# Will this change to a Trainium2 kernel pass its check?

The kernel runs 3 model parts in a row (gemma1b, dsv2, olmo1) on the 8 cores of one Trainium2 chip. It is written with Tile and Bass and kept as a source tree under src/, which a build step joins into one file. The check builds it, runs it in the instruction-level simulator with the race detector on, and compares the outputs with a reference. The source before the change passes.

## The change

~~~diff
--- a/src/common/lanes.py
+++ b/src/common/lanes.py
@@ -9,7 +9,8 @@
     def done(self, inst):
         inst.then_inc(self.sem, 1)
         self.count += 1
-        return Mark(self.sem, self.count)
+        self.last = Mark(self.sem, self.count)
+        return self.last
     def wait(self, *marks):
         want = {}
         for m in flat(marks):
--- a/src/common/stream.py
+++ b/src/common/stream.py
@@ -1,4 +1,6 @@
 from src.common.lanes import Mark
+def tiles(dram, k0, k1, p=128):
+    return dram[p * k0 : p * k1, :].rearrange("(k p) c -> p k c", p=p)
 class Stream:
     def __init__(self, k, depth=16):
         self.k, self.depth, self.count = k, depth, 0
--- a/src/dsv2/fold.py
+++ b/src/dsv2/fold.py
@@ -13,7 +13,7 @@
         sb.put("fold", [128, 384], F32, "D", LAST - 1536)
     dest, raw, n = sb[f"d_{what}"], sb[f"d_{what}_raw"], {"wkv": 192, "wq": 384}[what]
     temp = sb["fold"][:, 0:n]
-    dve.wait(k.m[f"d_{what}_raw"], k.m["gains1"], k.m.get("folded"))
+    dve.wait(k.m.get(f"d_{what}_raw"), k.m.get(("loaded", f"d_{what}_raw")), k.m["gains1"], k.m.get("folded"))
     if j < 7:
         a = ts(dve, temp, raw[:, j + 9, :], g[:, j + 9 : j + 10], ALU.mult)
         dve.wait(a)
@@ -24,7 +24,7 @@
             a = ts(dve, out, src, g[:, j : j + 1], ALU.mult)
     k.m["folded"] = k.m[f"d_{what}"] = a
 def fold_lift(k):
-    k.dve.wait(k.m["d_lift_raw"], k.m["gains1"])
+    k.dve.wait(k.m["loaded", "d_lift"], k.m["gains1"])
     for j in range(4):
         k.m["d_lift"] = ts(k.dve, k.sb["d_lift"][:, j, :], k.sb["d_lift"][:, j, :], k.g["d_c"][:, j : j + 1], ALU.mult)
 def turn_tables(k, bank):
--- a/src/dsv2/inputs.py
+++ b/src/dsv2/inputs.py
@@ -1,32 +1,31 @@
 import concourse.bass as bass
 from src.common.consts import Batch
 from src.common.kit import BF
+from src.common.stream import tiles
 from src.dsv2.config import FF, HIDDEN, PAD
 def load_small(k):
     batch = Batch(k, k.pool, "dsv2_small")
     for name in ("cos", "sin"):
         batch.load(k.sb.tiny(f"d_{name}", [128, 2, 32], BF)[:], k.ins[f"dsv2_{name}"].rearrange("(i p) c -> p i c", p=128))
     k.m["dsv2_small"] = batch.mark()
-def _tiles(k, name):
-    return k.ins[f"dsv2_{name}"].rearrange("(k p) c -> p k c", p=128)
 def load_kv(k, after=()):
-    kv, raw = _tiles(k, "w_kv"), k.sb["d_wkv_raw"]
+    kv, raw = tiles(k.ins["dsv2_w_kv"], 0, 16), k.sb["d_wkv_raw"]
     k.m["d_wkv_raw"] = [k.stream.load(raw[:, :, 0:128], kv[:, :, bass.ds((k.sp_pid // 2) * 128, 128)], after),
                         k.stream.load(raw[:, :, 128:192], kv[:, :, 512:576])]
-def load_queries(k, after=()):
-    k.m["d_wq_raw"] = k.stream.load(k.sb["d_wq_raw"][:], _tiles(k, "w_q"), after)
-    k.m["d_lift_raw"] = k.stream.load(k.sb["d_lift"][:], _tiles(k, "w_lift"))
-def load_wo(k, after=()):
-    k.m["d_wo"] = k.stream.load(k.sb["d_wo"][:], _tiles(k, "w_o"), after)
-def load_up(k, name, part, after):
-    out, tiles = k.sb[f"d_{name}"][:, 0 : 16 * FF].rearrange("p (k c) -> p k c", k=16), slice(8 * part, 8 * part + 8)
-    k.m.setdefault(f"d_{name}", []).append(k.stream.load(out[:, tiles, :], _tiles(k, f"w_{name}")[:, tiles, :], after))
+def load_tiles(k, name, k0, k1, after=()):
+    out = {"w_q": "d_wq_raw", "w_lift": "d_lift", "w_o": "d_wo"}[name]
+    k.m.setdefault(("loaded", out), []).append(k.stream.load(k.sb[out][:, k0:k1, :], tiles(k.ins[f"dsv2_{name}"], k0, k1), after))
+def load_up(k, name, k0, k1, after):
+    out = k.sb[f"d_{name}"][:, FF * k0 : FF * k1].rearrange("p (k c) -> p k c", c=FF)
+    k.m.setdefault(f"d_{name}", []).append(k.stream.load(out, tiles(k.ins[f"dsv2_w_{name}"], k0, k1), after))
 def pad(k, after):
     k.pool.wait(after)
     for name in ("d_gate", "d_up"):
         k.m["d_pad"] = k.pool.done(k.nc.gpsimd.memset(k.sb[name][:, 16 * FF : 16 * FF + PAD], 0.0))
-def load_down(k, after):
-    down, n = k.ins["dsv2_w_down"], HIDDEN[-1][1]
-    k.m["d_down"] = [k.stream.load(k.sb["d_down"][:, 0:5, :], down[0:640, :].rearrange("(k p) c -> p k c", p=128), after),
-                     k.stream.load(k.sb["d_down"][0:n, 5, :], down[640:684, :])]
+def load_down(k, k0, k1, after):
+    down, n, full = k.ins["dsv2_w_down"], HIDDEN[-1][1], min(k1, 5)
+    if k0 < full:
+        k.m.setdefault("d_down", []).append(k.stream.load(k.sb["d_down"][:, k0:full, :], tiles(down, k0, full), after))
+    if k1 == 6:
+        k.m.setdefault("d_down", []).append(k.stream.load(k.sb["d_down"][0:n, 5, :], down[640:684, :], after))
 
--- a/src/dsv2/mlp.py
+++ b/src/dsv2/mlp.py
@@ -25,6 +25,24 @@
     a = k.banks.free[bank] = tt(k.dve, sb["d_b"][0:size, slot, 0:n], k.banks.acc(bank, size, n), sb["r2"][0:size, c0 : c0 + n], ALU.mult)
     k.dve.wait(a, k.m["d_a free", slot])
     k.m["d_s free", slot] = k.m["d_hid", g, j] = tt(k.dve, sb["d_hid"][0:size, j, c0 : c0 + n], sb["d_s"][0:size, slot, 0:n], sb["d_b"][0:size, slot, 0:n], ALU.mult)
+def down_first(k, i, half, bank, on_act):
+    sb, (c0, n) = k.sb, GROUPS[0]
+    y = k.banks.acc(bank, 128, 4 * n).rearrange("p (s t) -> p s t", s=4)
+    k.pe.wait(k.m["d_down"], k.banks.free[bank])
+    for s in range(4):
+        m = 2 * (4 * half + s) + i
+        for j, (_, size) in enumerate(HIDDEN):
+            k.pe.wait(k.m["d_hid", 0, j])
+            t = mm(k, y[:, s, :], sb["d_down"][0:size, j, 128 * m : 128 * m + 128], sb["d_hid"][0:size, j, c0 : c0 + n], j == 0, j == 5,
+                   mark=j == 5)
+    lane, src = k.act if on_act else k.dve, sb["d_y_src0"]
+    lane.wait(t)
+    out = src[:, 4 * half : 4 * half + 4, i, :]
+    k.banks.free[bank] = act_copy(k, out, y) if on_act else copy(k.dve, out, y)
+    k.m["d_y part", half] = k.banks.free[bank]
+    if half:
+        k.m["d_y", 0, i] = k.exchange.scatter(sb["d_y_dst0"][:, :, i, :], src[:, :, i, :], "R p S t -> S p R t",
+                                              after=[k.m["d_y part", 0], k.m["d_y part", 1]])
 def down_tile(k, g, i, s, bank, on_act):
     sb, (c0, n) = k.sb, GROUPS[g]
     src, dst, m = sb[f"d_y_src{g}"], sb[f"d_y_dst{g}"], 2 * s + i
--- a/src/dsv2/out.py
+++ b/src/dsv2/out.py
@@ -5,7 +5,7 @@
 from src.dsv2.config import YT
 def w_o(k, banks, h):
     sb = k.sb
-    k.pe.wait(k.m["d_mix", h], k.m["d_wo"])
+    k.pe.wait(k.m["d_mix", h], k.m["loaded", "d_wo"])
     for m in (0, 1):
         k.pe.wait(k.banks.free[banks[m]] if h == 0 else None)
         for r in range(8):
--- a/src/gemma1b/inputs.py
+++ b/src/gemma1b/inputs.py
@@ -1,6 +1,7 @@
 import numpy as np
 import concourse.bass as bass
 from src.common.consts import NEVER, Batch, inline
+from src.common.stream import tiles
 from src.gemma1b.config import FF, HIDDEN, KT, PAD, WINDOW
 def masks():
     out = []
@@ -8,38 +9,36 @@
         gap = np.arange(p, 384, 2)[:, None] - np.arange(384)[None, :]
         out.append(np.where((gap >= 0) & (gap < WINDOW), 0.0, NEVER))
     return np.stack(out, axis=1)
-def _tiles(k, name):
-    return k.ins[f"gemma1b_{name}"].rearrange("(k p) c -> p k c", p=128)
 def load_x(k):
     x, cols = k.ins["gemma1b_x"].rearrange("(i p) d -> p i d", p=128), [slice(384 * i, 384 * i + 384) for i in range(3)]
     k.m["x"] = [k.stream.load(k.sb["x_tok"][:, :, c], x[:, :, c]) for c in cols]
+    k.m["cos"] = [k.stream.load(k.sb[name][:], k.ins[f"gemma1b_{name}"].rearrange("(i p) d -> p i d", p=128)) for name in ("cos", "sin")]
 def load_qkv(k):
     for name, cols in (("w_k", slice(0, 256)), ("w_q", slice(512, 768)), ("w_v", slice(256, 512))):
-        k.m[name] = k.stream.load(k.sb["w_qkv"][:, :, cols], _tiles(k, name))
+        k.m[name] = k.stream.load(k.sb["w_qkv"][:, :, cols], tiles(k.ins[f"gemma1b_{name}"], 0, KT))
 def load_out(k):
     rows, x48 = k.ins["gemma1b_x"], k.sb["x48"]
     k.m["x48"] = [k.stream.load(x48[0:32, :], rows[bass.ds(k.sp_pid * 32, 32), :]), k.stream.load(x48[32:48, :], rows[bass.ds(k.sp_pid * 16 + 256, 16), :])]
-    k.m["w_o"] = k.stream.load(k.sb["w_o"][:], _tiles(k, "w_o"))
-def hidden(k, name):
-    return k.sb[name][:, 0 : KT * FF].rearrange("p (k c) -> p k c", k=KT)
-def load_mlp(k, name, after=()):
-    if name != "w_down":
-        k.m[name] = k.stream.load(hidden(k, name), _tiles(k, name), after)
-        return
+    k.m["w_o"] = k.stream.load(k.sb["w_o"][:], tiles(k.ins["gemma1b_w_o"], 0, 8))
+def load_up(k, name, k0, k1, after=()):
+    out = k.sb[name][:, FF * k0 : FF * k1].rearrange("p (k c) -> p k c", c=FF)
+    k.m.setdefault(name, []).append(k.stream.load(out, tiles(k.ins[f"gemma1b_{name}"], k0, k1), after))
+def load_down(k, k0, k1, after=()):
     down, n = k.ins["gemma1b_w_down"], HIDDEN[-1][1]
-    k.m["w_down"] = [k.stream.load(k.sb["w_down"][:, 0:6, :], down[0:768, :].rearrange("(k p) c -> p k c", p=128), after),
-                     k.stream.load(k.sb["w_down"][0:n, 6, :], down[768:864, :])]
+    full = min(k1, 6)
+    if k0 < full:
+        k.m.setdefault("w_down", []).append(k.stream.load(k.sb["w_down"][:, k0:full, :], tiles(down, k0, full), after))
+    if k1 == 7:
+        k.m.setdefault("w_down", []).append(k.stream.load(k.sb["w_down"][0:n, 6, :], down[768:864, :], after))
 def pad(k):
     for name in ("w_gate", "w_up"):
         k.m["pad"] = k.pool.done(k.nc.gpsimd.memset(k.sb[name][:, KT * FF : KT * FF + PAD], 0.0))
 def load_small(k):
     sb = k.sb
-    a, c = Batch(k, k.act, "gemma_cos"), Batch(k, k.act, "gemma_own")
-    for name in ("cos", "sin"):
-        a.load(sb[name][:], k.ins[f"gemma1b_{name}"].rearrange("(i p) d -> p i d", p=128))
+    a, c = Batch(k, k.act, "gemma_gains"), Batch(k, k.act, "gemma_own")
     for i, name in enumerate(("g_kn", "g_qn")):
         a.load(sb["head_gains"][0:1, 256 * i : 256 * i + 256], k.ins[f"gemma1b_{name}"].rearrange("(a c) -> a c", a=1))
-    k.m["cos"] = a.mark()
+    k.m["g_n"] = a.mark()
     own, mask = bass.ds(k.act_pid % 2, 1), inline(k, "gemma_mask", masks())
     for name in ("cos", "sin"):
         src, t = k.ins[f"gemma1b_{name}"].rearrange("(i two) d -> i two d", two=2), sb[f"{name}_q"]
--- a/src/gemma1b/mlp.py
+++ b/src/gemma1b/mlp.py
@@ -31,6 +31,7 @@
     lane.wait(t)
     e = k.banks.free[bank] = act_copy(k, out, y) if on_act else copy(k.dve, out, y)
     k.m.setdefault(("y parts", g), []).append(e)
+    k.m[f"y{g} parts"] = k.pe.last
     if m % 3 == 2:
         part = slice(m - 2, m + 1)
         k.m["y", g, m // 3] = k.exchange.scatter(dst[:, :, part, :], src[:, :, part, :], "R p S k t -> S p R k t", after=k.m["y parts", g])
--- a/src/gemma1b/tables.py
+++ b/src/gemma1b/tables.py
@@ -1,7 +1,7 @@
 from src.common.kit import ALU
 from src.common.ops import mm, tt
 def spread_gains(k, bank):
-    k.pe.wait(k.m["cos"], k.m["ones"], k.banks.free[bank])
+    k.pe.wait(k.m["g_n"], k.m["ones"], k.banks.free[bank])
     k.m["head gains"] = mm(k, k.banks.acc(bank, 128, 512), k.sb["ones"][0:1, :], k.sb["head_gains"][0:1, :], True, True, mark=True)
 def build(k, what, bank, part=None):
     sb, dve = k.sb, k.dve
--- a/src/olmo1/attend.py
+++ b/src/olmo1/attend.py
@@ -47,7 +47,7 @@
     k.m["o_new v"] = k.banks.free[new_bank] = tt(k.dve, sb["o_qxk"][:], sb["o_vT"][:], w, ALU.mult)
 def mix(k, first, last, bank):
     sb, out = k.sb, k.banks.acc(bank, 128, PAIRS)
-    k.pe.wait(k.m["o_pT"], k.m["o_v", 0], k.m["o_v", 1], k.m["o_v", 2], k.banks.free[bank] if first == 0 else None)
+    k.pe.wait(k.m["o_pT"], k.m["o_v"], k.banks.free[bank] if first == 0 else None)
     for pair in range(first, last):
         v = sb["o_v0"][:, pair, :] if pair < 64 else sb["o_v1"][:, pair - 64, :]
         t = mm(k, out[:, pair : pair + 1], v, sb["o_pT"][:, pair : pair + 1], True, True, mark=pair == last - 1)
--- a/src/olmo1/inputs.py
+++ b/src/olmo1/inputs.py
@@ -1,13 +1,15 @@
+from src.common.stream import tiles
 from src.olmo1.config import CHUNK
 def load_keys(k, chunk, after):
     h, b = divmod(CHUNK * chunk, 48)
     k.m["keys", chunk] = k.stream.load(k.sb["o_keys"][:, chunk % 2], k.ins["olmo1_k_past"][b : b + CHUNK, h, :, :].rearrange("b s e -> s b e"), after)
-def load_projection(k, i, after):
-    name = "qkv"[i]
-    k.m["o_w raw", i] = k.stream.load(k.sb["o_w"][:, :, 256 * i : 256 * i + 256], k.ins[f"olmo1_w_{name}"].rearrange("(k p) c -> p k c", p=128), after)
+def load_projection(k, i, k0, k1, after):
+    out, name = k.sb["o_w"][:, k0:k1, 256 * i : 256 * i + 256], "qkv"[i]
+    k.m.setdefault(("o_w", i), []).append(k.stream.load(out, tiles(k.ins[f"olmo1_w_{name}"], k0, k1), after))
 def load_values(k, part, after):
-    h, b0, b1, out = ((0, 0, 48, k.sb["o_v0"][:, 0:48, :]), (1, 0, 16, k.sb["o_v0"][:, 48:64, :]), (1, 16, 48, k.sb["o_v1"][:]))[part]
-    k.m["o_v", part] = k.stream.load(out, k.ins["olmo1_v_past"][b0:b1, h, :, :].rearrange("b s e -> s b e"), after)
+    h, b = divmod(CHUNK * part, 48)
+    out = k.sb["o_v0"][:, CHUNK * part : CHUNK * part + CHUNK, :] if part < 4 else k.sb["o_v1"][:, CHUNK * (part - 4) : CHUNK * (part - 3), :]
+    k.m.setdefault("o_v", []).append(k.stream.load(out, k.ins["olmo1_v_past"][b : b + CHUNK, h, :, :].rearrange("b s e -> s b e"), after))
 def load_wo(k, after):
-    k.m["o_wo"] = k.stream.load(k.sb["o_wo"][:], k.ins["olmo1_w_o"].rearrange("(k p) c -> p k c", p=128), after)
+    k.m["o_wo"] = k.stream.load(k.sb["o_wo"][:], tiles(k.ins["olmo1_w_o"], 0, 16), after)
 
--- a/src/olmo1/plan.py
+++ b/src/olmo1/plan.py
@@ -5,7 +5,8 @@
     at = row("C", 0, ("o_v0", [128, 64, 128], BF), ("y1T", [128, 8, 2, 48], BF), ("o_c", [128, 16, 48], BF), ("o_sq", [128, 16, 48], BF),
              ("o_mix", [128, 8, 2, 48], BF))
     assert at <= 22656
-    row("C", 22656, ("o_keys", [128, 2, 16, 128], BF))
+    row("C", 0, ("o_keys", [128, 2, 16, 128], BF))
+    row("D", 30208, ("o_cg", [128, 16, 48], BF))
     at = row("D", 32768, ("o_v1", [128, 32, 128], BF), ("o_qk", [128, 4, 48], BF), ("o_vT", [128, 96], F32), ("o_q", [128, 96], BF),
              ("o_qxk", [128, 96], F32), ("o_s", [128, 96], F32))
     assert at <= 43712
--- a/src/olmo1/project.py
+++ b/src/olmo1/project.py
@@ -1,5 +1,5 @@
 from src.common.kit import ALU, BF, F32
-from src.common.norms import column_sums, over_tiles, squares
+from src.common.norms import column_sums, over_tiles, over_tokens, squares
 from src.common.ops import copy, mm, rsqrt, stt, ts, tt
 def prepare(k):
     sb, dve = k.sb, k.dve
@@ -9,11 +9,6 @@
     dve.wait(a)
     k.m["o_rot"] = stt(dve, sb.tiny("o_rot", [128, 128], BF)[:], k.c["swap128"], k.g["sin"], temp[:], ALU.mult, ALU.add)
     k.m["ones_f"] = k.pool.done(k.nc.gpsimd.memset(sb.tiny("ones_f", [128, 1], F32)[:], 1.0))
-def fold(k, i):
-    k.dve.wait(k.m["o_w raw", i], k.m["gains1"])
-    for j in range(16):
-        w = k.sb["o_w"][:, j, 256 * i : 256 * i + 256]
-        k.m["o_w", i] = ts(k.dve, w, w, k.g["o_a"][:, j : j + 1], ALU.mult)
 def send(k):
     k.m["y1T"] = k.exchange.gather(k.sb["y1T"][:], k.sb["y1b"][:, :, 0:48], "R p m t -> S p R m t", after=[k.m["y1b", 0, 0], k.m["y1b", 0, 1]])
 def center(k, bank):
@@ -21,13 +16,15 @@
     mean, t = column_sums(k, bank, [y[:, j, :] for j in range(16)], sb["over2048"][:], [k.m["y1T"], k.m["over2048"]])
     k.dve.wait(k.m["y1T"], t)
     k.m["o_c"] = k.banks.free[bank] = tt(k.dve, sb["o_c"][:], y, over_tiles(mean, 16), ALU.subtract)
+    k.dve.wait(k.m["o_c"])
+    k.m["o_cg"] = tt(k.dve, sb["o_cg"][:], sb["o_c"][:], over_tokens(k.g["o_a"], 48), ALU.mult)
     k.m["o_sq"] = squares(k, sb["o_c"][:], k.m["o_c"], sb["o_sq"][:])
 def project(k, i, bank):
     out = k.banks.acc(bank, 128, 288).rearrange("p (t b) -> p t b", t=6)
-    k.pe.wait(k.m["o_c"], k.m["o_w", i], k.banks.free[bank] if i == 0 else None)
+    k.pe.wait(k.m["o_cg"], k.m["o_w", i], k.banks.free[bank] if i == 0 else None)
     for part in (2 * i, 2 * i + 1):
         for j in range(16):
-            k.m["o_qkv"] = mm(k, out[:, part, :], k.sb["o_w"][:, j, 128 * part : 128 * part + 128], k.sb["o_c"][:, j, :], j == 0, j == 15, mark=j == 15)
+            k.m["o_qkv"] = mm(k, out[:, part, :], k.sb["o_w"][:, j, 128 * part : 128 * part + 128], k.sb["o_cg"][:, j, :], j == 0, j == 15, mark=j == 15)
 def token_scales(k, bank):
     sb = k.sb
     scale = sb.tiny("o_scale", [128, 48], F32)
--- a/src/schedule.py
+++ b/src/schedule.py
@@ -19,8 +19,8 @@
     act_tables.use(k, "exp")
     inputs.load_qkv(k)
     inputs.load_out(k)
-    inputs.load_mlp(k, "w_gate")
-    inputs.load_mlp(k, "w_up")
+    for k0 in (0, 3, 6):
+        inputs.load_up(k, "w_gate", k0, k0 + 3)
     inputs.pad(k)
     consts.load_second(k)
     d_inputs.load_small(k)
@@ -28,35 +28,37 @@
     consts.turn_gains(k, 0, 7)
     turn_x.turn_tile(k, 0)
     turn_x.turn_tile(k, 1)
-    tables.spread_gains(k, 7)
     for kt in range(2, 9):
         turn_x.turn_tile(k, kt)
         qkv.keys(k, kt - 2)
-        if kt in (3, 5, 7, 8):
-            tables.build(k, "k", 7, (3, 5, 7, 8).index(kt))
-        if kt in (4, 6, 8):
-            turn_x.token_squares(k, (4, 6, 8).index(kt))
+        if kt in (3, 5):
+            turn_x.token_squares(k, (3, 5).index(kt))
+    turn_x.token_squares(k, 2)
     qkv.keys(k, 7)
     qkv.keys(k, 8)
     turn_x.token_scales(k)
     qkv.project(k, "q", 0)
+    tables.spread_gains(k, 1)
+    tables.build(k, "k", 1)
     qkv.rotate(k, "k", 0, 0)
     qkv.project(k, "q", 1)
     qkv.rotate(k, "k", 1, 1)
     qkv.turn_rotated(k, "k", 0, 0)
-    tables.build(k, "q", 7)
+    tables.build(k, "q", 1)
     qkv.project(k, "v", 0)
     qkv.rotate(k, "k", 2, 0)
     qkv.turn_rotated(k, "k", 1, 1)
     qkv.rotate(k, "q", 0, 1)
     qkv.values(k, 0)
     qkv.project(k, "v", 1)
+    inputs.load_up(k, "w_up", 0, 3, k.pe.last)
     qkv.turn_rotated(k, "k", 2, 0)
     qkv.rotate(k, "q", 1, 0)
     qkv.turn_rotated(k, "q", 0, 1)
     attend.scores(k, 0, 2)
     qkv.values(k, 1)
     qkv.project(k, "v", 2)
+    inputs.load_up(k, "w_up", 3, 6, k.pe.last)
     qkv.turn_rotated(k, "q", 1, 0)
     attend.scores(k, 1, 3)
     qkv.values(k, 2)
@@ -65,35 +67,41 @@
     attend.turn_probs(k, 1, 5)
     attend.mix(k, 7)
 def gemma1b_out(k):
-    inputs.load_mlp(k, "w_down", k.m["mix"].ready)
-    d_inputs.load_kv(k, [k.m["kr", "q", 1], k.m["xo"]])
     consts.turn_gains(k, 1, 6)
     fold.turn_tables(k, 7)
+    inputs.load_up(k, "w_up", 6, 9, k.m["mix"])
+    inputs.load_down(k, 0, 3)
     out.w_o(k, 0)
     out.residual(k, 0, 1, 0)
-    d_inputs.load_queries(k, k.m["hT", 0].ready)
     out.residual(k, 1, 6, 0)
     act_tables.use(k, "gelu")
 def gemma1b_mlp(k):
     done = [k.m["x1", 1], k.m["y_attn"]]
-    d_inputs.load_wo(k)
-    for name in ("gate", "up"):
-        for part in (0, 1):
-            d_inputs.load_up(k, name, part, done)
+    paced = (
+        lambda after: (inputs.load_down(k, 3, 7, after),),
+        lambda after: (d_inputs.load_kv(k, [after, k.m["kr", "q", 1], k.m["xo"]]),),
+        lambda after: (d_inputs.load_tiles(k, "w_q", 0, 8, after),),
+        lambda after: (d_inputs.load_tiles(k, "w_q", 8, 16, after),),
+        lambda after: (d_inputs.load_tiles(k, "w_lift", 0, 4, after),),
+        lambda after: (d_inputs.load_tiles(k, "w_o", 0, 16, after),),
+        lambda after: (d_inputs.load_up(k, "gate", 0, 4, [after, *done]),),
+    )
     d_inputs.pad(k, done)
     for j in range(7):
+        paced[j](k.pe.last if j else k.m["hT", 0])
         mlp.up_tile(k, 0, j, ((2, 3)[j % 2], (4, 5)[j % 2]))
-        for i in {1: (0, 1), 2: (2, 3), 3: (4, 5), 4: (6, 7), 5: (8,)}.get(j, ()):
+        for i in {3: (0, 1, 2), 4: (3, 4, 5), 5: (6, 7, 8)}.get(j, ()):
             fold.fold_tile(k, "wkv", i)
-    fold.fold_tile(k, "wq", 0)
     for m in range(9):
         mlp.down_tile(k, 0, m, (6, 7, 0, 1)[m % 4], m % 2 == 1)
-        if m < 8:
-            fold.fold_tile(k, "wq", m + 1)
+        fold.fold_tile(k, "wq", m)
+        if m in (0, 3):
+            d_inputs.load_up(k, "gate", 4 + 4 * (m == 3), 8 + 4 * (m == 3), k.pe.last)
     fold.fold_lift(k)
     for j in range(3):
         mlp.up_tile(k, 1, j, ((2, 3)[j % 2], (4, 5)[j % 2]))
     act_tables.use(k, "exp")
+    d_inputs.load_up(k, "gate", 12, 16, k.m["y", 0, 2])
     finish.finish(k, 0, 1, 6)
     finish.hand_over(k, 7)
     act_tables.use(k, "gelu")
@@ -107,14 +115,14 @@
             o_inputs.load_keys(k, n // 2 + 2, k.m["keys read", n // 2])
 def dsv2_attention(k):
     k.m["kT free"] = [k.m["hid", 1, 6]]
-    for chunk in (0, 1):
-        o_inputs.load_keys(k, chunk, [k.m["folded"]])
     project.latents(k, 0)
     for part, bank in ((2, 1), (0, 2), (1, 3)):
         project.query_tile(k, part, bank)
     project.rotate_queries(k, 4)
     for m in range(9):
         mlp.down_tile(k, 1, m, (5, 6, 7)[m % 3], m % 2 == 1)
+    for k0 in (0, 4, 8, 12):
+        d_inputs.load_up(k, "up", k0, k0 + 4, k.m["kvT"])
     lift.latent_squares(k)
     lift.keys(k, 0, 0)
     lift.keys(k, 1, 1)
@@ -126,75 +134,81 @@
     lift.scale_keys(k, 1, 1)
     d_attend.scores(k, 0, 6)
     d_attend.scores(k, 1, 7)
-    turn_keys(k, 0, 1)
+    finish.finish(k, 1, 4, 5)
     for h in (0, 1):
         d_attend.turn_probs(k, h, h)
         d_attend.mix(k, h, 2 + h)
-    turn_keys(k, 2, 3)
-    finish.finish(k, 1, 0, 1)
     finish.rows(k, 0, (6, 7))
     finish.rows(k, 1, (0, 1))
+    d_inputs.load_down(k, 0, 2, [k.m["folded"], k.m["d_mix", 1]])
     d_out.w_o(k, (2, 3), 0)
     d_out.w_o(k, (2, 3), 1)
     d_out.residual(k, 0, 2)
     d_out.residual(k, 1, 3)
     d_out.send_sums(k, 6)
-    turn_keys(k, 4, 5, 6, 7)
     o_project.prepare(k)
 def dsv2_mlp_first(k):
+    d_inputs.load_down(k, 2, 4, k.m["xg", 1])
+    d_inputs.load_down(k, 4, 6, ())
+    o_w_free = [k.m["y", 1, 2].read, k.m["y0_rows", 1].read, k.m["y1 parts"]]
+    for k0 in (0, 8):
+        o_inputs.load_projection(k, 0, k0, k0 + 8, o_w_free)
     d_out.token_scales(k, 5)
     act_tables.use(k, "silu")
     for j in range(6):
         d_mlp.gate(k, 0, j, j % 2)
         d_mlp.up(k, 0, j, 2 + j % 2)
-        if j < 4:
-            turn_keys(k, 8 + j)
-    d_inputs.load_down(k, k.m["keys read", 5])
-    for i in (0, 1):
-        for s in range(8):
-            d_mlp.down_tile(k, 0, i, s, 4 + s % 4, s % 2 == 1)
+    for i in (0, 1):
+        for half in (0, 1):
+            d_mlp.down_first(k, i, half, 4 + 2 * i + half, half == 1)
 def dsv2_rest_and_olmo1(k):
     gate = lambda j: d_mlp.gate(k, 1, j, j % 2)
     up = lambda j: d_mlp.up(k, 1, j, 2 + j % 2)
-    after = [k.m["y", 1, 2].read, k.m["y0_rows", 1].read]
-    for i in range(3):
-        o_inputs.load_projection(k, i, after)
-    o_inputs.load_values(k, 0, ())
-    o_inputs.load_values(k, 1, ())
-    o_inputs.load_values(k, 2, ())
-    o_inputs.load_wo(k, ())
+    act_tables.use(k, "silu")
     gate(0), up(0)
     for i in (0, 1):
         d_mlp.finish(k, 0, i, 7)
     o_project.send(k)
+    act_tables.use(k, "exp")
+    for i in (1, 2):
+        for k0 in (0, 8):
+            o_inputs.load_projection(k, i, k0, k0 + 8, k.m["y1T"])
+    for c in (0, 1):
+        o_inputs.load_keys(k, c, k.m["d_y", 0, 1])
     gate(1), up(1)
-    act_tables.use(k, "exp")
     o_project.center(k, 4)
-    for i in range(3):
-        o_project.fold(k, i)
     gate(2)
     for i in range(3):
         o_project.project(k, i, 5)
     o_project.token_scales(k, 4)
+    turn_keys(k, 0, 1, 2, 3)
     up(2)
     o_project.rotate(k, 6, 5)
     gate(3)
+    turn_keys(k, 4, 5, 6, 7)
+    up(3)
+    turn_keys(k, 8, 9, 10, 11)
+    for part in (2, 3, 4, 5, 0, 1):
+        o_inputs.load_values(k, part, k.m["keys read", 5] if part == 0 else ())
+    o_inputs.load_wo(k, ())
+    gate(4)
     o_attend.scores(k, 0, 96, 4)
-    up(3)
+    up(4)
     o_attend.turn_scores(k, 4, 5, 6)
-    gate(4)
+    gate(5)
     o_attend.softmax(k, 5, 6)
-    up(4)
-    act_tables.use(k, "silu")
-    o_attend.turn_probs(k, 7, 6)
-    o_attend.mix(k, 0, 96, 4)
-    gate(5), up(5)
-    act_tables.use(k, "exp")
-    o_out.w_o(k, 4)
-    o_out.rows(k, 5)
+    up(5)
     for i in (0, 1):
         for s in range(8):
-            d_mlp.down_tile(k, 1, i, s, (0, 1, 2, 3, 6)[s % 5], s % 2 == 1)
+            d_mlp.down_tile(k, 1, i, s, (0, 1, 2, 3)[s % 4], s % 2 == 1)
+            if (i, s) == (0, 0):
+                o_attend.turn_probs(k, 7, 6)
+            if (i, s) == (0, 3):
+                o_attend.mix(k, 0, 96, 4)
+            if (i, s) == (1, 2):
+                o_out.w_o(k, 4)
+            if (i, s) == (1, 4):
+                o_out.rows(k, 5)
     for i in (0, 1):
         d_mlp.finish(k, 1, i, 7)
         rows.rows(k, i, i)
~~~

## Review

The change moves weight loads and retimes them with lane marks such as k.pe.last. Which files make up src/, so that memory placement can be found?

~~~text
$ wc -l src/*
    1 src/NAME
  206 src/build.py
    3 src/common/act_tables.py
   35 src/common/arena.py
   10 src/common/banks.py
   79 src/common/consts.py
   19 src/common/exchange.py
   12 src/common/finished.py
   33 src/common/kit.py
   28 src/common/lanes.py
   23 src/common/norms.py
   28 src/common/ops.py
   21 src/common/softmax.py
   14 src/common/stream.py
    7 src/common/warm.py
   28 src/dsv2/attend.py
    6 src/dsv2/config.py
   44 src/dsv2/fold.py
   31 src/dsv2/inputs.py
   37 src/dsv2/lift.py
   50 src/dsv2/mlp.py
   46 src/dsv2/out.py
   21 src/dsv2/plan.py
   46 src/dsv2/project.py
   10 src/dsv2/rows.py
   35 src/gemma1b/attend.py
    9 src/gemma1b/config.py
   32 src/gemma1b/finish.py
   50 src/gemma1b/inputs.py
   44 src/gemma1b/mlp.py
   38 src/gemma1b/out.py
   24 src/gemma1b/plan.py
   58 src/gemma1b/qkv.py
   18 src/gemma1b/tables.py
   43 src/gemma1b/turn_x.py
   37 src/main.py
   57 src/olmo1/attend.py
    3 src/olmo1/config.py
   12 src/olmo1/inputs.py
   14 src/olmo1/keys.py
   19 src/olmo1/out.py
   13 src/olmo1/plan.py
   49 src/olmo1/project.py
  212 src/schedule.py
 1605 total
~~~

The listing named the files, with a plan.py per model and common/arena.py. Where does each tile lie: which rows, offsets and sizes do the plans and other files set through row and put?

~~~text
$ grep -rnE 'row\(|\.put\(|^             \(|assert|LAST|lane\(' src
src/olmo1/plan.py:4:    row("B", 0, ("o_kT", [128, 96, 128], BF), ("o_w", [128, 16, 768], BF))
src/olmo1/plan.py:5:    at = row("C", 0, ("o_v0", [128, 64, 128], BF), ("y1T", [128, 8, 2, 48], BF), ("o_c", [128, 16, 48], BF), ("o_sq", [128, 16, 48], BF),
src/olmo1/plan.py:6:             ("o_mix", [128, 8, 2, 48], BF))
src/olmo1/plan.py:7:    assert at <= 22656
src/olmo1/plan.py:8:    row("C", 22656, ("o_keys", [128, 2, 16, 128], BF))
src/olmo1/plan.py:9:    at = row("D", 32768, ("o_v1", [128, 32, 128], BF), ("o_qk", [128, 4, 48], BF), ("o_vT", [128, 96], F32), ("o_q", [128, 96], BF),
src/olmo1/plan.py:10:             ("o_qxk", [128, 96], F32), ("o_s", [128, 96], F32))
src/olmo1/plan.py:11:    assert at <= 43712
src/olmo1/plan.py:12:    row("D", 62176 - 8192, ("o_wo", [128, 16, 256], BF))
src/olmo1/plan.py:13:    row("D", 31744, ("o_e", [96, 128], F32), ("o_p", [96, 128], BF), ("o_pT", [128, 96], BF))
src/gemma1b/plan.py:5:    row("A", 0, ("x_tok", [128, 3, 1152], BF), ("xT", [128, 9, 384], BF), ("w_qkv", [128, 9, 768], BF), ("w_o", [128, 8, 1152], BF))
src/gemma1b/plan.py:6:    row("B", 0, ("w_gate", [128, KT * FF + PAD], BF), ("w_up", [128, KT * FF + PAD], BF), ("w_down", [128, 7, 1152], BF))
src/gemma1b/plan.py:7:    row("C", 22656, ("junk", [128, 3, 1152], BF), ("x48", [48, 1152], BF))
src/gemma1b/plan.py:8:    at = row("D", 0, ("mask", [128, 2, 384], BF), ("cos", [128, 3, 128], BF), ("sin", [128, 3, 128], BF),
src/gemma1b/plan.py:9:             ("head_gains", [1, 512], BF), ("ck", [128, 3, 256], F32), ("sk", [128, 3, 256], F32),
src/gemma1b/plan.py:10:             ("cq", [128, 2, 256], F32), ("sq", [128, 2, 256], F32), ("kT", [128, 2, 384], BF), ("qT", [128, 2, 192], BF),
src/gemma1b/plan.py:11:             ("v", [128, 3, 256], BF), ("t1", [128, 2, 256], F32), ("t2", [128, 2, 256], F32), ("kr", [128, 2, 256], BF),
src/gemma1b/plan.py:12:             ("prob", [128, 2, 384], F32), ("probn", [128, 2, 384], BF), ("probT", [128, 3, 192], BF))
src/gemma1b/plan.py:13:    at = row("D", at, ("mix_src", [128, 8, 2, 24], BF), ("mix", [128, 8, 2, 24], BF), ("cos_q", [128, 2, 128], BF),
src/gemma1b/plan.py:14:             ("sin_q", [128, 2, 128], BF))
src/gemma1b/plan.py:15:    assert at <= 32768
src/gemma1b/plan.py:16:    at = row("D", 32768, ("xo", [128, 9, 48], BF), ("nsq", [128, 9, 48], BF), ("yg", [128, 9, 48], F32),
src/gemma1b/plan.py:17:             ("x1", [128, 9, 48], F32), ("x1g", [128, 9, 48], F32), ("h_src0", [128, 9, 32], BF), ("h_src1", [128, 9, 16], BF),
src/gemma1b/plan.py:18:             ("y0b0", [128, 9, 32], BF), ("y0b1", [128, 9, 16], BF), ("y0_tok0", [32, 1152], BF))
src/gemma1b/plan.py:19:    assert at <= 43712
src/gemma1b/plan.py:20:    row("D", 29824, ("y0_tok1", [16, 1152], BF))
src/gemma1b/plan.py:21:    at = row("D", 0, ("hT0", [128, 8, 9, 32], BF), ("hT1", [128, 8, 9, 16], BF), ("act1", [128, 2, 256], BF), ("hid", [128, 7, 384], BF))
src/gemma1b/plan.py:22:    at = row("D", at, ("y_src0", [128, 8, 9, 32], BF), ("y_dst0", [128, 8, 9, 32], BF), ("y_src1", [128, 8, 9, 16], BF),
src/gemma1b/plan.py:23:             ("y_dst1", [128, 8, 9, 16], BF))
src/gemma1b/plan.py:24:    assert at <= 29824
src/common/arena.py:15:        assert at % 32 == 0 and at + size <= room, (name, zone, at, size, room)
src/common/arena.py:24:        return self.put(name, shape, dtype, "CONST", at)
src/common/arena.py:25:    def row(self, zone, at, *items):
src/common/arena.py:30:            self.put(name, shape, dtype, zone, at)
src/dsv2/plan.py:5:    row("C", 0, ("d_wq", [128, 9, 384], BF), ("d_wkv", [128, 9, 192], BF), ("d_lift", [128, 4, 512], BF), ("d_wo", [128, 16, 256], BF),
src/dsv2/plan.py:7:    row("C", 27264, ("d_wq_raw", [128, 16, 384], BF), ("d_wkv_raw", [128, 16, 192], BF))
src/dsv2/plan.py:8:    row("A", 0, ("d_gate", [128, 16 * FF + PAD], BF), ("d_up", [128, 16 * FF + PAD], BF))
src/dsv2/plan.py:9:    row("D", 43712, ("yT", [128, 8, 9, 32], BF), ("r", [128, 8, 32], F32), ("kvT", [128, 8, 2, 128], BF), ("kv_src", [128, 2, 128], BF),
src/dsv2/plan.py:13:    row("D", 0, ("lat_sq", [128, 4, 256], BF), ("lat_r", [128, 256], F32), ("d_v", [128, 2, 256], BF), ("d_prob", [128, 2, 384], F32),
src/dsv2/plan.py:15:    row("D", 13312, ("d_mix", [128, 8, 2, 256], BF))
(48 lines in all)
~~~

What is the old order of gemma1b_mlp, finish and dsv2 in src/schedule.py, and where do turn_keys and load_keys stand?

~~~text
$ cat -n src/schedule.py | sed -n '80,159p'
80	    for name in ("gate", "up"):
81	        for part in (0, 1):
82	            d_inputs.load_up(k, name, part, done)
83	    d_inputs.pad(k, done)
84	    for j in range(7):
85	        mlp.up_tile(k, 0, j, ((2, 3)[j % 2], (4, 5)[j % 2]))
86	        for i in {1: (0, 1), 2: (2, 3), 3: (4, 5), 4: (6, 7), 5: (8,)}.get(j, ()):
87	            fold.fold_tile(k, "wkv", i)
88	    fold.fold_tile(k, "wq", 0)
89	    for m in range(9):
90	        mlp.down_tile(k, 0, m, (6, 7, 0, 1)[m % 4], m % 2 == 1)
91	        if m < 8:
92	            fold.fold_tile(k, "wq", m + 1)
93	    fold.fold_lift(k)
94	    for j in range(3):
95	        mlp.up_tile(k, 1, j, ((2, 3)[j % 2], (4, 5)[j % 2]))
96	    act_tables.use(k, "exp")
97	    finish.finish(k, 0, 1, 6)
98	    finish.hand_over(k, 7)
99	    act_tables.use(k, "gelu")
100	    for j in range(3, 7):
101	        mlp.up_tile(k, 1, j, ((2, 3)[j % 2], (4, 5)[j % 2]))
102	    act_tables.use(k, "exp")
103	def turn_keys(k, *halves):
104	    for n in halves:
105	        o_keys.turn_half(k, n // 2, n % 2, (4, 5)[n % 2], n % 2 == 1)
106	        if n % 2 and n // 2 < 4:
107	            o_inputs.load_keys(k, n // 2 + 2, k.m["keys read", n // 2])
108	def dsv2_attention(k):
109	    k.m["kT free"] = [k.m["hid", 1, 6]]
110	    for chunk in (0, 1):
111	        o_inputs.load_keys(k, chunk, [k.m["folded"]])
112	    project.latents(k, 0)
113	    for part, bank in ((2, 1), (0, 2), (1, 3)):
114	        project.query_tile(k, part, bank)
115	    project.rotate_queries(k, 4)
116	    for m in range(9):
117	        mlp.down_tile(k, 1, m, (5, 6, 7)[m % 3], m % 2 == 1)
118	    lift.latent_squares(k)
119	    lift.keys(k, 0, 0)
120	    lift.keys(k, 1, 1)
121	    lift.latent_scales(k, 2)
122	    project.rotate_keys(k, 4)
123	    lift.values(k, 0, 3)
124	    lift.values(k, 1, 5)
125	    lift.scale_keys(k, 0, 0)
126	    lift.scale_keys(k, 1, 1)
127	    d_attend.scores(k, 0, 6)
128	    d_attend.scores(k, 1, 7)
129	    turn_keys(k, 0, 1)
130	    for h in (0, 1):
131	        d_attend.turn_probs(k, h, h)
132	        d_attend.mix(k, h, 2 + h)
133	    turn_keys(k, 2, 3)
134	    finish.finish(k, 1, 0, 1)
135	    finish.rows(k, 0, (6, 7))
136	    finish.rows(k, 1, (0, 1))
137	    d_out.w_o(k, (2, 3), 0)
138	    d_out.w_o(k, (2, 3), 1)
139	    d_out.residual(k, 0, 2)
140	    d_out.residual(k, 1, 3)
141	    d_out.send_sums(k, 6)
142	    turn_keys(k, 4, 5, 6, 7)
143	    o_project.prepare(k)
144	def dsv2_mlp_first(k):
145	    d_out.token_scales(k, 5)
146	    act_tables.use(k, "silu")
147	    for j in range(6):
148	        d_mlp.gate(k, 0, j, j % 2)
149	        d_mlp.up(k, 0, j, 2 + j % 2)
150	        if j < 4:
151	            turn_keys(k, 8 + j)
152	    d_inputs.load_down(k, k.m["keys read", 5])
153	    for i in (0, 1):
154	        for s in range(8):
155	            d_mlp.down_tile(k, 0, i, s, 4 + s % 4, s % 2 == 1)
156	def dsv2_rest_and_olmo1(k):
157	    gate = lambda j: d_mlp.gate(k, 1, j, j % 2)
158	    up = lambda j: d_mlp.up(k, 1, j, 2 + j % 2)
159	    after = [k.m["y", 1, 2].read, k.m["y0_rows", 1].read]
~~~

What does exchange.py define: which marks do scatter and gather return, with which fields?

~~~text
$ grep -rnE . src/common/exchange.py
1:from src.common.lanes import Mark
2:class Exchange:
3:    def __init__(self, k):
4:        self.k, self.all_read = k, []
5:    def _send(self, after, out, in_, **word):
6:        pool = self.k.pool
7:        pool.wait(after)
8:        n = len(self.all_read)
9:        arrived, read = self.k.tc.alloc_semaphore(f"arrived{n}"), self.k.tc.alloc_semaphore(f"read{n}")
10:        trigger = pool.eng.remote_dma_broadcast_einops(out, in_, remote_sem=arrived, local_sem=read, **word)
11:        mark = Mark(arrived, trigger.ins.remote_sem_inc())
12:        mark.read = Mark(read, pool.eng.remote_dma_broadcast_local_sem_inc)
13:        mark.ready = after
14:        self.all_read.append(mark.read)
15:        return mark
16:    def gather(self, out, in_, word, after=()):
17:        return self._send(after, out, in_, repeat=word)
18:    def scatter(self, out, in_, word, after=()):
19:        return self._send(after, out, in_, rearrange=word)
~~~

Exchange marks carry arrival, read and ready. Hazards named: build reading cos without its wait, bank 1 holding head gains, o_cg at D 30208 over y0_tok1. Does tables.build wait for cos?

~~~text
$ cat -n src/gemma1b/tables.py | sed -n '1,18p'
1	from src.common.kit import ALU
2	from src.common.ops import mm, tt
3	def spread_gains(k, bank):
4	    k.pe.wait(k.m["cos"], k.m["ones"], k.banks.free[bank])
5	    k.m["head gains"] = mm(k, k.banks.acc(bank, 128, 512), k.sb["ones"][0:1, :], k.sb["head_gains"][0:1, :], True, True, mark=True)
6	def build(k, what, bank, part=None):
7	    sb, dve = k.sb, k.dve
8	    dve.wait(k.m["head gains"], k.m["cos"] if what == "k" else k.m["own"])
9	    gains, tail = k.banks.acc(bank, 128, 256, 0 if what == "k" else 256), "" if what == "k" else "_q"
10	    for rows, tiles in (((slice(0, 128), slice(0, 3)),) if what == "k" else ((slice(0, 128), slice(0, 1)), (slice(0, 64), slice(1, 2)))):
11	        for i, (table, src) in enumerate((("c" + what, "cos" + tail), ("s" + what, "sin" + tail))):
12	            out, x = sb[table][rows, tiles, :], sb[src][rows, tiles, :]
13	            for half in (0, 1):
14	                if part not in (None, 2 * i + half):
15	                    continue
16	                g = gains[rows, 128 * half : 128 * half + 128].unsqueeze(1).to_broadcast(list(x.shape))
17	                k.m["table", what] = tt(dve, out[:, :, 128 * half : 128 * half + 128], x, g, ALU.mult)
18	    k.banks.free[bank] = k.m["table", what]
~~~

Hazard still to decide: bank 1 must hold the head gains from spread_gains until build of q. Which banks do keys, project, rotate, turn_rotated and values in qkv.py write and free?

~~~text
$ cat -n src/gemma1b/qkv.py | sed -n '1,58p'
1	import concourse.bass as bass
2	from src.common.kit import ACT, ALU, F32
3	from src.common.ops import activate, copy, mm, rsqrt, stt, tt, turn
4	from src.gemma1b.config import KT
5	COLS = {"k": slice(0, 256), "v": slice(256, 512), "q": slice(512, 768)}
6	BANK = {("k", 0): 2, ("k", 1): 3, ("k", 2): 4, ("q", 0): 5, ("q", 1): 6, ("v", 0): 7, ("v", 1): 0, ("v", 2): 1}
7	def _mm(k, what, i, kt):
8	    w, n = k.sb["w_qkv"][:, kt, COLS[what]], _rows(what, i)
9	    if what == "q":
10	        x = k.sb["xT"][:, kt, bass.ds(k.pe_parity + 256 * i, n, step=2)]
11	    else:
12	        x = k.sb["xT"][:, kt, 128 * i : 128 * i + 128]
13	    return mm(k, k.banks.acc(BANK[what, i], n, 256), x, w, kt == 0, kt == KT - 1, mark=kt == KT - 1)
14	def keys(k, kt):
15	    k.pe.wait(k.m["xT"][kt], k.m["w_k"], [k.banks.free[BANK["k", i]] for i in range(3)])
16	    for i in range(3):
17	        k.m["proj", "k", i] = _mm(k, "k", i, kt)
18	def project(k, what, i):
19	    k.pe.wait(k.m["xT"], k.m[f"w_{what}"], k.banks.free[BANK[what, i]])
20	    for kt in range(KT):
21	        k.m["proj", what, i] = _mm(k, what, i, kt)
22	def values(k, i):
23	    bank = BANK["v", i]
24	    k.act.wait(k.m["proj", "v", i], k.m["r"])
25	    e = activate(k, k.sb["v"][:, i, :], k.banks.acc(bank, 128, 256), ACT.Copy, scale=k.sb["x_r"][:, i : i + 1])
26	    k.banks.free[bank] = e
27	    k.m.setdefault("v", []).append(e)
28	def _rows(what, i):
29	    return 64 if (what, i) == ("q", 1) else 128
30	def rotate(k, what, i, slot):
31	    sb, dve, pool, n = k.sb, k.dve, k.pool, _rows(what, i)
32	    if "h_ssq" not in sb.tensors:
33	        sb.tiny("h_ssq", [128, 5], F32), sb.tiny("h_rr", [128, 5], F32)
34	    src, at = k.banks.acc(BANK[what, i], n, 256), i + 3 * (what == "q")
35	    ssq, rr = sb["h_ssq"][0:n, at : at + 1], sb["h_rr"][0:n, at : at + 1]
36	    k.act.wait(k.m["proj", what, i], k.m.get("junk"))
37	    a = k.m["junk"] = activate(k, sb["junk"][0:n, 0, 0:256], src, ACT.Square, accum=ssq)
38	    k.act.wait(a, k.m["ew"])
39	    a = rsqrt(k, rr, rr, ssq, 1.0 / 256, sb["x_ew"][0:n, i : i + 1])
40	    dve.wait(a, k.m["table", what], k.m.get(("t free", slot)))
41	    c, s = "c" + what, "s" + what
42	    t1, t2, kr = sb["t1"][0:n, slot, :], sb["t2"][0:n, slot, :], sb["kr"][0:n, slot, :]
43	    stt(dve, t1, src, rr, sb[c][0:n, i, :], ALU.mult, ALU.mult)
44	    a = stt(dve, t2, src, rr, sb[s][0:n, i, :], ALU.mult, ALU.mult)
45	    k.banks.free[BANK[what, i]] = a
46	    pool.wait(a, k.m.get(("kr free", slot)))
47	    tt(pool, kr[:, 0:128], t1[:, 0:128], t2[:, 128:256], ALU.subtract)
48	    k.m["t free", slot] = k.m["kr", what, i] = tt(pool, kr[:, 128:256], t1[:, 128:256], t2[:, 0:128], ALU.add)
49	def turn_rotated(k, what, i, slot):
50	    sb, n, bank = k.sb, _rows(what, i), BANK[what, i]
51	    k.pe.wait(k.m["kr", what, i], k.banks.free[bank])
52	    for half in (0, 1):
53	        t = turn(k, k.banks.turn(bank, 128, n, n * half), sb["kr"][0:n, slot, 128 * half : 128 * half + 128], k.c["ident"][0:n, 0:n], mark=half == 1)
54	    k.m["kr free", slot] = t
55	    k.dve.wait(t)
56	    e = copy(k.dve, sb[f"{what}T"][:, :, 128 * i : 128 * i + n], k.banks.turn(bank, 128, 2 * n).rearrange("p (h t) -> p h t", h=2))
57	    k.banks.free[bank] = e
58	    k.m.setdefault(f"{what}T", []).append(e)
~~~

The plan puts y0_tok1 at D 29824 with 2304 bytes, so it shares bytes with the new o_cg at D 30208. What do finish and finish.rows wait for, and who reads y0_tok1 last?

~~~text
$ cat -n src/gemma1b/finish.py | sed -n '1,32p'
1	from src.common.kit import ALU, F32
2	from src.common.norms import squares, token_scale
3	from src.common.ops import act_copy, tt, turn
4	from src.gemma1b.config import GROUPS, KT
5	from src.gemma1b.mlp import total
6	from src.gemma1b.out import after_norm, own
7	def finish(k, g, bank, sum_bank):
8	    sb, t = k.sb, own(g)
9	    y, ready = total(k, g, bank)
10	    k.banks.free[bank], a = after_norm(k, g, y, ready, k.g["g_m2"], sum_bank)
11	    k.dve.wait(a)
12	    k.m["y0b", g] = tt(k.dve, sb[f"y0b{g}"][:], sb["yg"][:, :, t], sb["x1"][:, :, t], ALU.add)
13	def hand_over(k, bank):
14	    sb = k.sb
15	    y, sq = sb["y0b0"][:], sb["nsq"][:, :, own(0)]
16	    k.m["yT"] = k.exchange.gather(sb["yT"][:], y, "R p k t -> S p R k t", after=[k.m["y0b", 0]])
17	    a = squares(k, y, k.m["y0b", 0], sq)
18	    ones = [sb["twos"][:] if kt < 7 else sb["ones"][:] for kt in range(KT)]
19	    a = token_scale(k, sq, [a, k.m["twos"]], sb.tiny("r_src", [128, 32], F32)[:], 2048, bank, ones)
20	    k.m["r"] = k.exchange.gather(sb["r"][:], sb["r_src"][:], "R p t -> S p R t", after=[a])
21	def rows(k, g, banks):
22	    sb, n = k.sb, GROUPS[g][1]
23	    k.pe.wait(k.m["y0b", g])
24	    done = []
25	    for b, k0, k1 in ((banks[0], 0, 5), (banks[1], 5, 9)):
26	        k.pe.wait(k.banks.free[b])
27	        for kt in range(k0, k1):
28	            t = turn(k, k.banks.turn(b, n, 128, 128 * (kt - k0)), sb[f"y0b{g}"][:, kt, :], k.c["ident"], mark=kt == k1 - 1)
29	        k.act.wait(t)
30	        e = k.banks.free[b] = act_copy(k, sb[f"y0_tok{g}"][:, 128 * k0 : 128 * k1], k.banks.turn(b, n, 128 * (k1 - k0)))
31	        done.append(e)
32	    k.m["y0_rows", g] = k.exchange.gather(k.out_rows[g][:, :, :], sb[f"y0_tok{g}"][:], "R p f -> S R p f", after=done)
~~~

The old schedule to line 159 showed turn_keys inside dsv2 stages. What is the old order of the olmo stage that the change interleaves with the down projection?

~~~text
$ cat -n src/schedule.py | sed -n '156,212p'
156	def dsv2_rest_and_olmo1(k):
157	    gate = lambda j: d_mlp.gate(k, 1, j, j % 2)
158	    up = lambda j: d_mlp.up(k, 1, j, 2 + j % 2)
159	    after = [k.m["y", 1, 2].read, k.m["y0_rows", 1].read]
160	    for i in range(3):
161	        o_inputs.load_projection(k, i, after)
162	    o_inputs.load_values(k, 0, ())
163	    o_inputs.load_values(k, 1, ())
164	    o_inputs.load_values(k, 2, ())
165	    o_inputs.load_wo(k, ())
166	    gate(0), up(0)
167	    for i in (0, 1):
168	        d_mlp.finish(k, 0, i, 7)
169	    o_project.send(k)
170	    gate(1), up(1)
171	    act_tables.use(k, "exp")
172	    o_project.center(k, 4)
173	    for i in range(3):
174	        o_project.fold(k, i)
175	    gate(2)
176	    for i in range(3):
177	        o_project.project(k, i, 5)
178	    o_project.token_scales(k, 4)
179	    up(2)
180	    o_project.rotate(k, 6, 5)
181	    gate(3)
182	    o_attend.scores(k, 0, 96, 4)
183	    up(3)
184	    o_attend.turn_scores(k, 4, 5, 6)
185	    gate(4)
186	    o_attend.softmax(k, 5, 6)
187	    up(4)
188	    act_tables.use(k, "silu")
189	    o_attend.turn_probs(k, 7, 6)
190	    o_attend.mix(k, 0, 96, 4)
191	    gate(5), up(5)
192	    act_tables.use(k, "exp")
193	    o_out.w_o(k, 4)
194	    o_out.rows(k, 5)
195	    for i in (0, 1):
196	        for s in range(8):
197	            d_mlp.down_tile(k, 1, i, s, (0, 1, 2, 3, 6)[s % 5], s % 2 == 1)
198	    for i in (0, 1):
199	        d_mlp.finish(k, 1, i, 7)
200	        rows.rows(k, i, i)
201	def first(k):
202	    gemma1b_attention(k)
203	    gemma1b_out(k)
204	    gemma1b_mlp(k)
205	    dsv2_attention(k)
206	    k.pool.wait(k.m["y0_rows", 0], k.m["y0_rows", 1])
207	def second(k):
208	    k.pool.wait(k.exchange.all_read)
209	    dsv2_mlp_first(k)
210	    dsv2_rest_and_olmo1(k)
211	    k.pool.wait(k.m["y1_rows", 0], k.m["y1_rows", 1], k.m["y2_rows"], k.exchange.all_read)
212	    k.finished.mark_all()
~~~

finish.rows copies y0_tok1 on ACT and gathers it from there; build waits for cos, so that hazard is closed. New hazard: turn_keys with banks 4 and 5 now stands between project on bank 5 and rotate. Who reads bank 5 after project?

~~~text
$ cat -n src/olmo1/project.py | sed -n '1,49p'
1	from src.common.kit import ALU, BF, F32
2	from src.common.norms import column_sums, over_tiles, squares
3	from src.common.ops import copy, mm, rsqrt, stt, ts, tt
4	def prepare(k):
5	    sb, dve = k.sb, k.dve
6	    temp = sb.tiny("o_rot_t", [128, 128], F32)
7	    dve.wait(k.m["consts"], k.m["gains1"])
8	    a = ts(dve, temp[:], k.c["ident"], k.g["cos"], ALU.mult)
9	    dve.wait(a)
10	    k.m["o_rot"] = stt(dve, sb.tiny("o_rot", [128, 128], BF)[:], k.c["swap128"], k.g["sin"], temp[:], ALU.mult, ALU.add)
11	    k.m["ones_f"] = k.pool.done(k.nc.gpsimd.memset(sb.tiny("ones_f", [128, 1], F32)[:], 1.0))
12	def fold(k, i):
13	    k.dve.wait(k.m["o_w raw", i], k.m["gains1"])
14	    for j in range(16):
15	        w = k.sb["o_w"][:, j, 256 * i : 256 * i + 256]
16	        k.m["o_w", i] = ts(k.dve, w, w, k.g["o_a"][:, j : j + 1], ALU.mult)
17	def send(k):
18	    k.m["y1T"] = k.exchange.gather(k.sb["y1T"][:], k.sb["y1b"][:, :, 0:48], "R p m t -> S p R m t", after=[k.m["y1b", 0, 0], k.m["y1b", 0, 1]])
19	def center(k, bank):
20	    sb, y = k.sb, k.sb["y1T"][:].rearrange("p r m t -> p (r m) t")
21	    mean, t = column_sums(k, bank, [y[:, j, :] for j in range(16)], sb["over2048"][:], [k.m["y1T"], k.m["over2048"]])
22	    k.dve.wait(k.m["y1T"], t)
23	    k.m["o_c"] = k.banks.free[bank] = tt(k.dve, sb["o_c"][:], y, over_tiles(mean, 16), ALU.subtract)
24	    k.m["o_sq"] = squares(k, sb["o_c"][:], k.m["o_c"], sb["o_sq"][:])
25	def project(k, i, bank):
26	    out = k.banks.acc(bank, 128, 288).rearrange("p (t b) -> p t b", t=6)
27	    k.pe.wait(k.m["o_c"], k.m["o_w", i], k.banks.free[bank] if i == 0 else None)
28	    for part in (2 * i, 2 * i + 1):
29	        for j in range(16):
30	            k.m["o_qkv"] = mm(k, out[:, part, :], k.sb["o_w"][:, j, 128 * part : 128 * part + 128], k.sb["o_c"][:, j, :], j == 0, j == 15, mark=j == 15)
31	def token_scales(k, bank):
32	    sb = k.sb
33	    scale = sb.tiny("o_scale", [128, 48], F32)
34	    var, t = column_sums(k, bank, [sb["o_sq"][:, j, :] for j in range(16)], sb["over2048"][:], [k.m["o_sq"]])
35	    k.act.wait(t)
36	    k.m["o_scale"] = k.banks.free[bank] = rsqrt(k, scale[:], scale[:], var, 1.0, sb["eps"][:])
37	def rotate(k, bank, qkv_bank):
38	    sb, dve = k.sb, k.dve
39	    qkv = k.banks.acc(qkv_bank, 128, 288).rearrange("p (t b) -> p t b", t=6)
40	    dve.wait(k.m["o_qkv"], k.m["o_scale"])
41	    a = tt(dve, sb["o_qk"][:], qkv[:, 0:4, :], over_tiles(sb["o_scale"][:], 4), ALU.mult)
42	    k.m["o_vT"] = k.banks.free[qkv_bank] = tt(dve, sb["o_vT"][:].rearrange("p (h b) -> p h b", h=2), qkv[:, 4:6, :], over_tiles(sb["o_scale"][:], 2), ALU.mult)
43	    k.pe.wait(a, k.m["o_rot"], k.banks.free[bank])
44	    rot = k.banks.acc(bank, 128, 192)
45	    t = mm(k, rot, sb["o_rot"][:], sb["o_qk"][:].rearrange("p a b -> p (a b)"), True, True, mark=True)
46	    dve.wait(t)
47	    k.m["o_q"] = copy(dve, sb["o_q"][:], rot[:, 0:96])
48	    dve.wait(k.m["o_q"])
49	    k.m["o_qxk"] = k.banks.free[bank] = tt(dve, sb["o_qxk"][:], sb["o_q"][:], rot[:, 96:192], ALU.mult)
~~~

turn_keys at line 105 picks bank 4 or 5 by n % 2. Does turn_half in src/olmo1/keys.py wait for banks.free of its bank, and which waits guard o_keys and o_kT?

~~~text
$ cat -n src/olmo1/keys.py | sed -n '1,14p'
1	from src.common.ops import act_copy, copy, turn
2	from src.olmo1.config import CHUNK
3	def turn_half(k, chunk, part, bank, on_act):
4	    sb = k.sb
5	    k.pe.wait(k.m["keys", chunk], k.banks.free[bank])
6	    for i in range(8):
7	        t = turn(k, k.banks.turn(bank, 128, 128, 128 * i), sb["o_keys"][:, chunk % 2, 8 * part + i, :], k.c["ident"], mark=i == 7)
8	    k.m["keys read", chunk] = t
9	    pair = CHUNK * chunk + 8 * part
10	    out, src = sb["o_kT"][:, pair : pair + 8, :].rearrange("p a s -> p (a s)"), k.banks.turn(bank, 128, 1024)
11	    lane = k.act if on_act else k.dve
12	    lane.wait(t, k.m["kT free"])
13	    e = k.banks.free[bank] = act_copy(k, out, src) if on_act else copy(k.dve, out, src)
14	    k.m.setdefault("o_kT", []).append(e)
~~~

rotate reads the projected sums in bank 5, yet turn_half n=1 and n=3 write bank 5 before it, waiting on banks.free[5], which project leaves as it was. Do acc and turn of banks.py name the same PSUM bytes?

~~~text
$ cat -n src/common/banks.py | sed -n '1,10p'
1	from concourse import mybir
2	class Banks:
3	    def __init__(self, nc):
4	        self.f32 = [nc.alloc_psum_tensor(f"bank{b}", [128, 512], mybir.dt.float32) for b in range(8)]
5	        self.bf16 = [t.bitcast(mybir.dt.bfloat16) for t in self.f32]
6	        self.free = [None] * 8
7	    def acc(self, b, n, cols, first=0):
8	        return self.f32[b][0:n, first : first + cols]
9	    def turn(self, b, n, cols, first=0):
10	        return self.bf16[b][0:n, first : first + cols]
~~~

acc and turn view one PSUM tensor, so rotate's DVE read of bank 5 meets the PE write. o_w, at B bytes 24576 to 49152, overlaps w_up and w_down, and the new y1 parts mark is to free them. In gemma1b/mlp.py, which PE instruction is the last marked one when down_tile sets that mark?

~~~text
$ cat -n src/gemma1b/mlp.py | sed -n '1,44p'
1	from src.common.kit import ACT, ALU
2	from src.common.ops import act_copy, activate, copy, mm, tt
3	from src.gemma1b.config import FF, GROUPS, HIDDEN, KT
4	def up_tile(k, g, j, banks):
5	    sb, pe = k.sb, k.pe
6	    first, n = GROUPS[g]
7	    (h0, size), cols, c0, slot = HIDDEN[j], 8 * n, 8 * first, j % 2
8	    for w, bank in zip(("w_gate", "w_up"), banks):
9	        pe.wait(k.m["hT", g], k.m[w], k.m["pad"], k.banks.free[bank])
10	        for kt in range(KT):
11	            t = mm(k, k.banks.acc(bank, 128, cols), sb[w][:, FF * kt + h0 : FF * kt + h0 + 128], sb[f"hT{g}"][:, :, kt, :],
12	                   kt == 0, kt == KT - 1, mark=kt == KT - 1)
13	        if w == "w_gate":
14	            k.act.wait(t, k.m.get(("act1 free", slot)))
15	            a = k.banks.free[bank] = activate(k, sb["act1"][0:size, slot, 0:cols], k.banks.acc(bank, size, cols), ACT.Gelu_apprx_tanh)
16	    k.dve.wait(a, t)
17	    e = tt(k.dve, sb["hid"][0:size, j, c0 : c0 + cols], sb["act1"][0:size, slot, 0:cols], k.banks.acc(banks[1], size, cols), ALU.mult)
18	    k.banks.free[banks[1]] = k.m["act1 free", slot] = k.m["hid", g, j] = e
19	def down_tile(k, g, m, bank, on_act):
20	    sb, pe = k.sb, k.pe
21	    first, n = GROUPS[g]
22	    cols, c0 = 8 * n, 8 * first
23	    src, dst = sb[f"y_src{g}"], sb[f"y_dst{g}"]
24	    pe.wait(k.m["w_down"], k.banks.free[bank])
25	    for j, (_, size) in enumerate(HIDDEN):
26	        pe.wait(k.m["hid", g, j])
27	        t = mm(k, k.banks.acc(bank, 128, cols), sb["w_down"][0:size, j, 128 * m : 128 * m + 128], sb["hid"][0:size, j, c0 : c0 + cols],
28	               j == 0, j == 6, mark=j == 6)
29	    out, y = src[:, :, m, :], k.banks.acc(bank, 128, cols).rearrange("p (s t) -> p s t", s=8)
30	    lane = k.act if on_act else k.dve
31	    lane.wait(t)
32	    e = k.banks.free[bank] = act_copy(k, out, y) if on_act else copy(k.dve, out, y)
33	    k.m.setdefault(("y parts", g), []).append(e)
34	    if m % 3 == 2:
35	        part = slice(m - 2, m + 1)
36	        k.m["y", g, m // 3] = k.exchange.scatter(dst[:, :, part, :], src[:, :, part, :], "R p S k t -> S p R k t", after=k.m["y parts", g])
37	def total(k, g, bank, chunks=(0, 1, 2)):
38	    n = GROUPS[g][1]
39	    y = k.banks.acc(bank, 128, 9 * n).rearrange("p (k t) -> p k t", k=KT)
40	    for c in chunks:
41	        k.pe.wait(k.m["y", g, c], k.banks.free[bank])
42	        for r in range(8):
43	            t = mm(k, y[:, 3 * c : 3 * c + 3, :], k.c["ident"], k.sb[f"y_dst{g}"][:, r, 3 * c : 3 * c + 3, :], r == 0, r == 7, mark=r == 7)
44	    return y, t
~~~

gemma1b/mlp.py line 28 marks the last w_down product, so y1 parts covers o_w.

## Verdict

1. The change moves turn_keys(0,1,2,3) to stand after o_project.project(k, i, 5) and before rotate(k, 6, 5).
2. Before, turn_keys ran in dsv2_attention and dsv2_mlp_first, so it never stood between them (schedule.py 129-151, 176-180).
3. turn_half takes bank 5 for n=1 and n=3 (schedule.py 105) and waits for banks.free[5] (keys.py 5), but project does not renew that entry; rotate renews it at project.py 42.
4. So PE writes keys over the sums in bank 5, and ACT copies them (keys.py 13). rotate's DVE reads (project.py 41-42) wait for o_qkv and o_scale. The n=2 copy on DVE orders the n=1 write before them, and the n=3 half's PE wait covers the n=1 ACT copy, but no wait in rotate covers the n=3 ACT copy. acc and turn are views of one tensor (banks.py 5-10), so the detector likely reports a race; without it the values would be wrong.
5. Closed: cos is waited for (tables.py 8); head gains in bank 1 stay until project v 2 (qkv.py 6); o_w waits for y1 parts (gemma1b/mlp.py 28); o_cg at D 30208 overlaps y0_tok1, but the pool waits for all_read (schedule.py 208) before it sends y1T.
6. Open: act_tables.py and olmo1/out.py were not read; they weigh less.

Forecast: data race.

## The check

~~~text
tile_stack_gemma1b_dsv2_olmo1.py: 42 modules, 1476 lines
E   concourse.bass_interp.WorkerRaceCondition: Worker process crashed during simulation: 1 (exit code 1), 2 (exit code 1), 3 (exit code 1), 4 (exit code 1), 5 (exit code 1), 6 (exit code 1), 7 (exit code 1), 8 (exit code 1)
E   Worker 1 raised bass_rust.PsumBankConflict: PSUM bank conflict (core 0): DVE READ(bank5) and the earlier Activation READ(bank5) both use PSUM bank 5, partitions 0-31, and nothing orders them: the earlier instruction is Activation instruction #122 and engine DVE is only synchronized with Activation instructions through #121. Two engines may not access one 2048-byte PSUM bank within the same 32-partition quadrant at the same time, reads included and whether or not their bytes overlap (here partitions 0-127 on Activation and 0-127 on DVE): the bank is one single-ported RAM per partition and the hardware does not arbitrate. On trn2 the NEFF runs to completion and NRT reports TRAINIUM_NC_ERROR_TYPE_PSUM_COLLISION (NRT_EXEC_COMPLETED_WITH_ERR, code 1004), a colliding read can return corrupted data and a colliding Activation or DVE write is mostly dropped; measured for every pairing of a PE write, an Activation read or write and a DVE read or write in one block, clean across quadrants and across banks. Order the two with a semaphore wait, or put them on different banks. (neuron-cc's sch
E   Prior Instruction I-2736 : ACT Activation wait:S[lane_pe]>=184 out=[dt.bfloat16@timed_kernel/o_kT_188_set+3072:[[12288, 128], [1, 1024]]] in=[dt.bfloat16@bank5_set:[[1024, 128], [1, 1024]], 0, 1, 0] func=ActivationFunctionType.Copy  update:S[lane_act]++1 layer=timed_kernel
E   Current Instruction I-2762 : DVE TensorTensor wait:S[lane_act]>=110 out=[dt.bfloat16@timed_kernel/o_qk_198_set:[[192, 128], [1, 192]]] in=[dt.float32@bank5_set:[[512, 128], [1, 192]], dt.float32@timed_kernel/o_scale_2667_set:[[48, 128], [0, 4], [1, 48]]] op=AluOpType.mult  update:S[lane_dve]++1 layer=timed_kernel
E   Prior READ AP: PhysicalAccessPattern(ap=[[1024, 128], [1, 1024]], offset=0, dtype=dt.bfloat16, dynamic_ap_info=None, memref='bank5', memsetref='bank5_set', shape_register=None, bass_ap=None)
E   Current READ AP: PhysicalAccessPattern(ap=[[512, 128], [1, 192]], offset=0, dtype=dt.float32, dynamic_ap_info=None, memref='bank5', memsetref='bank5_set', shape_register=None, bass_ap=None)
E   Prior Instruction Traceback:
E     File "test_sim_stack_gemma1b_dsv2_olmo1.py", line 1161, in test_tile_stack_gemma1b_dsv2_olmo1
E       _rtest()
E     File "test_sim_stack_gemma1b_dsv2_olmo1.py", line 867, in test_tile_stack_gemma1b_dsv2_olmo1
E       _ret = tile_stack_gemma1b_dsv2_olmo1_kernel(tc, ins, outs)
E     File "src/main.py:31, in tile_stack_gemma1b_dsv2_olmo1_kernel
E       schedule__second(k)
E     File "src/schedule.py:224, in schedule__second
E       schedule__dsv2_rest_and_olmo1(k)
E     File "src/schedule.py:184, in schedule__dsv2_rest_and_olmo1
E       schedule__turn_keys(k, 0, 1, 2, 3)
E     File "src/schedule.py:113, in schedule__turn_keys
E       olmo1_keys__turn_half(k, n // 2, n % 2, (4, 5)[n % 2], n % 2 == 1)
E     File "src/olmo1/keys.py:13, in olmo1_keys__turn_half
E       e = k.banks.free[bank] = common_ops__act_copy(k, out, src) if on_act else common_ops__copy(k.dve, out, src)
E     File "src/common/ops.py:12, in common_ops__act_copy
E       return common_ops__activate(k, out, in_, common_kit__ACT.Copy, scale=scale)
E     File "src/common/ops.py:10, in common_ops__activate
E       return k.act.done(k.nc.scalar.activation(out, in_, func, scale=scale, accum_out=accum, **kw))
E   Current Instruction Traceback:
E     File "test_sim_stack_gemma1b_dsv2_olmo1.py", line 1161, in test_tile_stack_gemma1b_dsv2_olmo1
E       _rtest()
E     File "test_sim_stack_gemma1b_dsv2_olmo1.py", line 867, in test_tile_stack_gemma1b_dsv2_olmo1
E       _ret = tile_stack_gemma1b_dsv2_olmo1_kernel(tc, ins, outs)
E     File "src/main.py:31, in tile_stack_gemma1b_dsv2_olmo1_kernel
E       schedule__second(k)
E     File "src/schedule.py:224, in schedule__second
E       schedule__dsv2_rest_and_olmo1(k)
E     File "src/schedule.py:186, in schedule__dsv2_rest_and_olmo1
E       olmo1_project__rotate(k, 6, 5)
E     File "src/olmo1/project.py:38, in olmo1_project__rotate
E       a = common_ops__tt(dve, sb["o_qk"][:], qkv[:, 0:4, :], common_norms__over_tiles(sb["o_scale"][:], 4), common_kit__ALU.mult)
E     File "src/common/ops.py:14, in common_ops__tt
E       return lane.done(lane.eng.tensor_tensor(out=out, in0=a, in1=b, op=op))
E   (The other workers' errors are in this exception's `raised`, and on stderr.)
1 failed
~~~

## Finding the cause

The check named bank 5, DVE in rotate and ACT in turn_half, as traced. Which banks does the changed rest stage use around project and rotate, so that one that is idle until rotate can be chosen?

~~~text
$ cat -n src/schedule.py | sed -n '145,216p'
145	    d_out.w_o(k, (2, 3), 1)
146	    d_out.residual(k, 0, 2)
147	    d_out.residual(k, 1, 3)
148	    d_out.send_sums(k, 6)
149	    o_project.prepare(k)
150	def dsv2_mlp_first(k):
151	    d_inputs.load_down(k, 2, 4, k.m["xg", 1])
152	    d_inputs.load_down(k, 4, 6, ())
153	    o_w_free = [k.m["y", 1, 2].read, k.m["y0_rows", 1].read, k.m["y1 parts"]]
154	    for k0 in (0, 8):
155	        o_inputs.load_projection(k, 0, k0, k0 + 8, o_w_free)
156	    d_out.token_scales(k, 5)
157	    act_tables.use(k, "silu")
158	    for j in range(6):
159	        d_mlp.gate(k, 0, j, j % 2)
160	        d_mlp.up(k, 0, j, 2 + j % 2)
161	    for i in (0, 1):
162	        for half in (0, 1):
163	            d_mlp.down_first(k, i, half, 4 + 2 * i + half, half == 1)
164	def dsv2_rest_and_olmo1(k):
165	    gate = lambda j: d_mlp.gate(k, 1, j, j % 2)
166	    up = lambda j: d_mlp.up(k, 1, j, 2 + j % 2)
167	    act_tables.use(k, "silu")
168	    gate(0), up(0)
169	    for i in (0, 1):
170	        d_mlp.finish(k, 0, i, 7)
171	    o_project.send(k)
172	    act_tables.use(k, "exp")
173	    for i in (1, 2):
174	        for k0 in (0, 8):
175	            o_inputs.load_projection(k, i, k0, k0 + 8, k.m["y1T"])
176	    for c in (0, 1):
177	        o_inputs.load_keys(k, c, k.m["d_y", 0, 1])
178	    gate(1), up(1)
179	    o_project.center(k, 4)
180	    gate(2)
181	    for i in range(3):
182	        o_project.project(k, i, 5)
183	    o_project.token_scales(k, 4)
184	    turn_keys(k, 0, 1, 2, 3)
185	    up(2)
186	    o_project.rotate(k, 6, 5)
187	    gate(3)
188	    turn_keys(k, 4, 5, 6, 7)
189	    up(3)
190	    turn_keys(k, 8, 9, 10, 11)
191	    for part in (2, 3, 4, 5, 0, 1):
192	        o_inputs.load_values(k, part, k.m["keys read", 5] if part == 0 else ())
193	    o_inputs.load_wo(k, ())
194	    gate(4)
195	    o_attend.scores(k, 0, 96, 4)
196	    up(4)
197	    o_attend.turn_scores(k, 4, 5, 6)
198	    gate(5)
199	    o_attend.softmax(k, 5, 6)
200	    up(5)
201	    for i in (0, 1):
202	        for s in range(8):
203	            d_mlp.down_tile(k, 1, i, s, (0, 1, 2, 3)[s % 4], s % 2 == 1)
204	            if (i, s) == (0, 0):
205	                o_attend.turn_probs(k, 7, 6)
206	            if (i, s) == (0, 3):
207	                o_attend.mix(k, 0, 96, 4)
208	            if (i, s) == (1, 2):
209	                o_out.w_o(k, 4)
210	            if (i, s) == (1, 4):
211	                o_out.rows(k, 5)
212	    for i in (0, 1):
213	        d_mlp.finish(k, 1, i, 7)
214	        rows.rows(k, i, i)
215	def first(k):
216	    gemma1b_attention(k)
~~~

The check stopped at the DVE read, so the later olmo output stage did not get judged. Which banks and waits does src/olmo1/out.py use for w_o and rows?

~~~text
$ cat -n src/olmo1/out.py | sed -n '1,19p'
1	from src.common.kit import ALU, BF
2	from src.common.ops import copy, mm, tt, turn
3	def w_o(k, bank):
4	    sb, out = k.sb, k.banks.acc(bank, 128, 96).rearrange("p (m b) -> p m b", m=2)
5	    k.pe.wait(k.m["o_mix"], k.m["o_wo"], k.banks.free[bank])
6	    for m in (0, 1):
7	        for j in range(16):
8	            t = mm(k, out[:, m, :], sb["o_wo"][:, j, 128 * m : 128 * m + 128], sb["o_mix"][:, j // 2, j % 2, :], j == 0, j == 15, mark=j == 15)
9	    y2 = sb.tiny("y2b", [128, 2, 48], BF)
10	    k.dve.wait(t)
11	    k.m["y2b"] = k.banks.free[bank] = tt(k.dve, y2[:], out, sb["y1b"][:, :, 0:48], ALU.add)
12	def rows(k, bank):
13	    tok = k.sb.tiny("y2_tok", [48, 256], BF)
14	    k.pe.wait(k.m["y2b"], k.banks.free[bank])
15	    for m in (0, 1):
16	        t = turn(k, k.banks.turn(bank, 48, 128, 128 * m), k.sb["y2b"][:, m, :], k.c["ident"], mark=True)
17	    k.dve.wait(t)
18	    a = k.banks.free[bank] = copy(k.dve, tok[:], k.banks.turn(bank, 48, 256))
19	    k.m["y2_rows"] = k.exchange.gather(k.out_rows[3][:, :, :], tok[:], "R p c -> S R p c", after=[a])
~~~

The message puts the other workers' errors in the exception's raised, and on stderr. Does check.log name bank 5, or another conflict that the same patch would have to cure?

~~~text
$ grep -rnE 'PsumBankConflict|RaceCondition|SemaphoreRace|uninitialized' check.log
509:E   concourse.bass_interp.WorkerRaceCondition: Worker process crashed during simulation: 1 (exit code 1), 2 (exit code 1), 3 (exit code 1), 4 (exit code 1), 5 (exit code 1), 6 (exit code 1), 7 (exit code 1), 8 (exit code 1)
510:E   Worker 1 raised bass_rust.PsumBankConflict: PSUM bank conflict (core 0): DVE READ(bank5) and the earlier Activation READ(bank5) both use PSUM bank 5, partitions 0-31, and nothing orders them: the earlier instruction is Activation instruction #122 and engine DVE is only synchronized with Activation instructions
~~~

act_tables.py was left unread, and the moved uses of exp and silu change the order on ACT. What does use emit?

~~~text
$ cat -n src/common/act_tables.py | sed -n '1,3p'
1	SETS = {"exp": "natural_log_exp_and_others", "gelu": "gelu_apprx_tanh_and_others", "silu": "silu_and_others"}
2	def use(k, name):
3	    k.nc.scalar.preload_act_table_set(SETS[name])
~~~

Worker 1 in check.log names bank 5. act_tables.use sets a table only, and out.py puts w_o and rows on banks handed to it. Lines 180 to 186 name bank 7 nowhere. Does moving the projected sums there order every access up to rotate?

The message names DVE reading bank 5 in rotate (project.py 38 in the changed file) and ACT's earlier read of bank 5 in turn_half (keys.py 13), with nothing ordering them. Line 182 of schedule.py puts the olmo projections in bank 5, to be kept until rotate on line 186. The changed line 184 calls turn_keys(0, 1, 2, 3) in between, and its odd halves take bank 5. project does not renew banks.free[5], so the n=1 half's PE wait is met by older work, and the n=3 half's by the n=1 copy; PE writes keys over the sums and ACT copies them, while rotate's own wait names o_qkv and o_scale, not the n=3 copy. Moving turn_keys to line 184 set it off. Bank 7 is freed by d_mlp.finish (lines 169-170) and taken next by turn_probs on line 205, after rotate.

~~~diff
--- a/src/schedule.py
+++ b/src/schedule.py
@@ -179,11 +179,11 @@
     o_project.center(k, 4)
     gate(2)
     for i in range(3):
-        o_project.project(k, i, 5)
+        o_project.project(k, i, 7)
     o_project.token_scales(k, 4)
     turn_keys(k, 0, 1, 2, 3)
     up(2)
-    o_project.rotate(k, 6, 5)
+    o_project.rotate(k, 6, 7)
     gate(3)
     turn_keys(k, 4, 5, 6, 7)
     up(3)
~~~

The bank 5 conflict should be gone, since the sums stay in bank 7 from project to rotate, and project and turn_probs both wait for banks.free[7]. The kernel likely passes; a later fault that this stop hid remains possible, for the last stage was not simulated to its end.

~~~text
tile_stack_gemma1b_dsv2_olmo1.py: 42 modules, 1476 lines
Relative error of output 0 in the simulator: 4.914e-03
Relative error of output 1 in the simulator: 6.593e-03
Relative error of output 2 in the simulator: 7.537e-03
1 passed
~~~

The fix was run again with one part left out at a time (lines of the changed kernel):
- src/schedule.py:182: needed; without it: E   AssertionError: relative error 8.349415e+26 > 2e-2 in output 2
- src/schedule.py:186: needed; without it: E   concourse.bass_interp.WorkerRaceCondition: Worker process crashed during simulation: 1 (exit code 1), 2 (exit code 1), 3 (exit code 1), 4 (exit code 1), 5 (exit code 1), 6 (exit code 1), 7 (exit c

## Why

In src/schedule.py the change puts turn_keys(k, 0, 1, 2, 3) between o_project.project, which fills PSUM bank 5, and o_project.rotate, which reads it. The odd halves of turn_half take that bank too: project leaves banks.free[5] as it was, so PE's wait there does not cover rotate's read, and rotate's reads wait for o_qkv and o_scale, not for the n=3 half's ACT copy. The check raised PsumBankConflict on that ACT read and rotate's DVE read of bank 5. By the lines PE also writes keys over the sums; the runs do not isolate that. With both on bank 7 the kernel passed; with either edit left out it failed.

In these runs project and rotate held on one bank that nothing else took between them, and failed on one that turn_keys took in between.

Read before the verdict: src/schedule.py:80-159, src/gemma1b/tables.py:1-18, src/gemma1b/qkv.py:1-58, src/gemma1b/finish.py:1-32, src/schedule.py:156-212, src/olmo1/project.py:1-49, src/olmo1/keys.py:1-14, src/common/banks.py:1-10, src/gemma1b/mlp.py:1-44.
